# Will this change to a Trainium2 kernel pass its check?

The kernel runs 3 model parts in a row (pe, gru, lumina) on the 8 cores of one Trainium2 chip. It is written with Tile and Bass and kept as a source tree under src/, which a build step joins into one file. The check builds it, runs it in the instruction-level simulator with the race detector on, and compares the outputs with a reference. The source before the change passes.

## The change

~~~diff
--- a/src/pe/back.py
+++ b/src/pe/back.py
@@ -1,14 +1,16 @@
 from src.common.sems import Sems, close
+from src.common.warm import warm
 from src.lumina import load as l_load
 from src.lumina import mod
 from src.pe import ln_m, load, proj
 def section(tc, a, t, k, ins, stream, tk):
     nc = tc.nc
-    s = Sems(tc, "pb", own="h2 mv fin", pe="vt ct md pj fm tr", act="vec cs", dve="xa st ag fi fo hr", pool="gm bb ve rs xm")
+    s = Sems(tc, "pb", own="h2 mv fin", pe="vt ct md pj fm tr", act="vec cs", dve="xa st ag fi fo hr", pool="gm pp px bb ve rs xm")
     done = {}
     a.used.clear()
     with tc.tile_critical(name="pe_back", done=done):
         ln_m.vectors(nc, a, t, k, s, stream, tk)
+        warm(nc, a, t, 8)
         proj.project(nc, a, t, s, "g")
         proj.project(nc, a, t, s, "e")
         mod.turn_cond(nc, a, t, k, s, stream, tk)
@@ -34,6 +36,7 @@
         ln_m.normalize(nc, t, s, "e")
         ln_m.store(nc, a, t, s, nc.vector, "e")
         mod.add_bias(nc, a, t, s, stream, tk)
+        proj.prepare(nc, t, s, stream, tk)
         ln_m.prepare(nc, t, s)
         for own in "ge":
             ln_m.rstd(nc, t, k, s, own)
--- a/src/pe/front.py
+++ b/src/pe/front.py
@@ -3,9 +3,9 @@
 from src.lumina import load as l_load
 from src.pe import attention, ln_a, load, proj, qkv
 from src.pe import config as c
-PE = """H12 T0 H3 T1 H2 B K0 T2 Q0 V0 T3 V1 x0 y0 T4 c0 c1 c2 T5 K1 c3 c4 c5 Q1 T6 k0 q0 T7 k1 V2 x1 T8 q1 y1 V3 T9
+PE = """H12 c0 c1 c2 T0 c3 c4 c5 T1 B K0 T2 Q0 V0 T3 V1 x0 y0 T4 T5 K1 Q1 T6 k0 q0 T7 k1 V2 x1 T8 q1 y1 V3 T9
         K2 V4 k2 Q2 x2 q2 y2"""
-ACT = "T0 W T1 B K0 T2 Q0 D0 V0 T3 V1 D1 T4 c0 c1 c2 y0 T5 K1 c3 c4 c5 Q1 T6 T7 V2 T8 y1 V3 T9 K2 V4 Q2 y2"
+ACT = "D0 D1 c0 c1 c2 T0 c3 c4 c5 W T1 B K0 T2 Q0 V0 T3 V1 T4 y0 T5 K1 Q1 T6 T7 V2 T8 y1 V3 T9 K2 V4 Q2 y2"
 DVE = """S0 G0 S1 N0 G1 S2 N1 A W G2 S3 N2 G3 F0 S4 N3 G4 x0 y0 S5 N4 G5 X0 S6 N5 G6 S7 N6 G7 S8 N7 G8 S9 N8 G9 F1 x1 y1
          k0 q0 N9 X1 k1 q1 x2 k2 X2 Z y2 q2"""
 UNIT = {"K": lambda g: 2 * g, "Q": lambda g: 2 * g + 1}
@@ -16,7 +16,7 @@
 def section(tc, a, t, k, ins, stream):
     nc = tc.nc
     s = Sems(tc, "pf", own="ws fin", pe="bm tr ct pj rt nr pv st2 po fl", act="be ht cd cs qb nq vv ex",
-             dve="fr vec st ag hr t1 qc ro sq nk kb cl fm rc nd", pool="ve rs wo pp px")
+             dve="fr vec st ag hr t1 qc ro sq nk kb cl fm rc nd", pool="ve rs wo")
     done = {}
     a.used.clear()
     with tc.tile_critical(name="pe_front", done=done):
@@ -31,7 +31,7 @@
             elif op == "B":
                 ln_a.biases(nc, a, t, s, stream, tk)
             elif op == "H":
-                warm(nc, a, t, i, 7)
+                warm(nc, a, t, i, 1)
             elif op in "xy":
                 qkv.norms(nc, a, t, k, s, UNIT[NORM[op]](i))
             elif op == "c":
@@ -86,7 +86,6 @@
         tk["w_down"] = load.down(nc, t, ins, stream, 1)
         tk |= l_load.modulation(nc, t, ins, stream)
         proj.fold_scale(nc, t, s, stream, tk)
-        proj.prepare(nc, t, s, stream, tk)
         close(nc, a, s, done, "dve act pe pool")
     return tk
 
--- a/src/pe/ln_m.py
+++ b/src/pe/ln_m.py
@@ -79,6 +79,7 @@
             for f in range(2):
                 scale(nc, t, s, eng, 4 * f + j, t["h2T"][:, 4 * f + j, 96:160], a.bank_bf(3 - j // 2, 64, at=128 * (j % 2) + 64 * f))
 def prepare(nc, t, s):
+    s.px.wait(nc.gpsimd, 2)
     for own in "ge":
         s.bb.up(nc.gpsimd.tensor_tensor(out=t["bb_" + own][:, :], in0=bc(t, own, 2), in1=bc(t, own, 3), op=ALU.mult))
 def residual(nc, t, s):
--- a/src/pe/load.py
+++ b/src/pe/load.py
@@ -4,7 +4,8 @@
 VECS = (("pe_g_m", 0, 8), ("pe_b_m", 8, 8), ("pe_b_up", 16, 32))
 BC = ("pe_ls_a", "pe_b_o", "pe_ls_m", "pe_b_down")
 def first(nc, t, ins, stream):
-    k = {"w": [], "cs": []}
+    k = {"w": []}
+    k["cs"] = [x for j in range(2) for x in rope.load(stream, nc.scalar, ins[("pe_cos", "pe_sin")[j]], t["csrow"], j, ((0, 4), (512, 4), (1024, 2)))]
     sp, pool = nc.sync, nc.gpsimd
     x = ins["pe_x"].rearrange("(n p) d -> p n d", p=128)
     weights = {0: (1, "pe_w_k"), 1: (0, "pe_w_q"), 2: (2, "pe_w_v")}
@@ -13,8 +14,6 @@
         if i in weights:
             m, name = weights[i]
             k["w"].append(stream.load(sp, t["wraw"][:, m, :, :], ins[name].rearrange("(p j) n -> p j n", j=8)))
-        if i in (3, 4):
-            k["cs"] += rope.load(stream, sp, ins[("pe_cos", "pe_sin")[i - 3]], t["csrow"], i - 3, ((0, 4), (512, 4), (1024, 2)))
     k["gb"] = [stream.load(pool, t["gb_a"][:, j, :], ins[name].rearrange("(p j) -> p j", j=8)) for j, name in enumerate(("pe_g_a", "pe_b_a"))]
     k["bqk"] = [stream.load(pool, t["bqk"][:, j : j + 1], ins[name].rearrange("(p o) -> p o", o=1)) for j, name in enumerate(("pe_b_q", "pe_b_k"))]
     k["bv"] = stream.load(pool, t["bvraw"][:, :], ins["pe_b_v"][:].partition_broadcast(1))
@@ -22,9 +21,9 @@
 def own_rows(nc, t, ins, pid):
     g = ins["pe_x"][c.FIRST :, :].rearrange("(t s) d -> t s d", t=c.STEPS)
     for s in range(c.STEPS):
-        nc.scalar.dma_start(out=t["xo_g"][16 * s : 16 * s + 16, :], in_=g[s, bass.ds(pid * 16, 16), :])
+        nc.gpsimd.dma_start(out=t["xo_g"][16 * s : 16 * s + 16, :], in_=g[s, bass.ds(pid * 16, 16), :])
     for n in range(2):
-        nc.scalar.dma_start(out=t["xo_e"][64 * n : 64 * n + 64, :], in_=ins["pe_x"][bass.ds(pid * 64, 64), 512 * n : 512 * n + 512])
+        nc.gpsimd.dma_start(out=t["xo_e"][64 * n : 64 * n + 64, :], in_=ins["pe_x"][bass.ds(pid * 64, 64), 512 * n : 512 * n + 512])
 def second(nc, t, ins, stream, tk):
     k = {}
     for ticket in tk["w"] + tk["cs"] + tk["gb"] + tk["bqk"] + [tk["bv"]]:
--- a/src/pe/plan.py
+++ b/src/pe/plan.py
@@ -35,8 +35,6 @@
     "V": ("D", 14336, (128, 10, 192), BF),
     "bvrow": ("D", 18176, (1, 128), BF),
     "bvraw": ("D", 18432, (1, 128), BF),
-    "tmp_g": ("D", 4096, (96, 1024), F32),
-    "tmp_e": ("D", 25600, (128, 512), F32),
     "sq0": ("D", 25600, (128, 512), BF),
     "sq1": ("D", 26624, (128, 512), BF),
     "rope_tmp": ("D", 32768, (128, 2, 512), BF),
--- a/src/pe/proj.py
+++ b/src/pe/proj.py
@@ -12,11 +12,10 @@
         s.wo.up(nc.gpsimd.tensor_tensor(out=t["w_o"][:, ch, :], in0=t["w_o"][:, ch, :], in1=t["bc_g"][:, 0, :], op=ALU.mult))
 def prepare(nc, t, s, stream, tk):
     pool = nc.gpsimd
-    s.nr.wait(pool, 6)
     for ticket in tk["bc"] + tk["bc_e"]:
         stream.need(pool, ticket)
     for own in "ge":
-        tmp, xb = t["tmp_" + own][:, :], t["xb_" + own][:, :]
+        tmp, xb = t["bb_" + own][:, :], t["xb_" + own][:, :]
         s.pp.up(pool.tensor_tensor(out=tmp, in0=bc(t, own, 0), in1=bc(t, own, 1), op=ALU.mult))
         s.pp.wait(pool, s.pp.count())
         s.px.up(pool.tensor_tensor(out=xb, in0=t["xo_" + own][:, :], in1=tmp, op=ALU.add))
@@ -33,6 +32,7 @@
         s.pj.up(last)
 def add(nc, a, t, s, own, n=0):
     s.pj.wait(nc.vector, n + 1 if own == "g" else 3)
+    s.px.wait(nc.vector, 1 if own == "g" else 2)
     rows, cols = slice(0, OWN[own]), slice(512 * n, 512 * n + 512)
     xb = t["xb_" + own][:, cols]
     s.xa.up(nc.vector.tensor_tensor(out=xb, in0=a.bank(n if own == "g" else 2, rows=rows), in1=xb, op=ALU.add))
--- a/src/pe/qkv.py
+++ b/src/pe/qkv.py
@@ -25,18 +25,18 @@
 def table_block(nc, a, t, k, s, x):
     j, at, w, tile = block(x)
     s.cd.wait(nc.tensor, 2 * j + 2)
-    s.cs.wait(nc.tensor, x - 1)
     for n in range(w):
-        last = rope.transpose(nc, t["csdup"], j, tile + n, w, n, k.ident, a.bank(4 + x % 2, 128 * w))
+        last = rope.transpose(nc, t["csdup"], j, tile + n, w, n, k.ident, a.bank(2 + x, 128 * w))
     s.ct.up(last)
 def store_block(nc, a, t, s, x):
     j, at, w, _ = block(x)
     s.ct.wait(nc.scalar, x + 1)
-    s.cs.up(nc.scalar.copy(t[("cosT", "sinT")[j]][:, at : at + 128 * w], a.bank(4 + x % 2, 128 * w)))
+    s.cs.up(nc.scalar.copy(t[("cosT", "sinT")[j]][:, at : at + 128 * w], a.bank(2 + x, 128 * w)))
 def project(nc, a, t, s, m):
     col, at, n, _ = unit(m)
     s.ws.wait(nc.tensor, 8)
     s.ht.wait(nc.tensor, (at + n) // 128)
+    s.cs.wait(nc.tensor, m % 2 + 1)
     s.nk.wait(nc.tensor, (m - 2) // 2 + 1 if m > 1 and m % 2 == 0 else 0)
     s.nq.wait(nc.tensor, (m - 2) // 2 + 1 if m > 1 and m % 2 else 0)
     ps = a.bank(2 + m % 2, n)
@@ -111,6 +111,7 @@
     s.ws.wait(nc.tensor, 8)
     s.ht.wait(nc.tensor, 2 * v + 2)
     s.be.wait(nc.tensor, 3)
+    s.cs.wait(nc.tensor, v % 2 + 5)
     s.vv.wait(nc.tensor, v - 1)
     for i in range(2):
         ps = a.bank(6 + v % 2, 128, at=128 * i)
--- a/src/schedule.py
+++ b/src/schedule.py
@@ -22,7 +22,6 @@
     a.place(LUMINA_EARLY)
     a.place(GRU_PLAN)
     a.place(LUMINA_PLAN)
-    load.own_rows(nc, t, ins, nc.scalar.partition_id())
     nc.vector.memset(t["ones"][:, :], 1.0)
     nc.vector.memset(t["V"][:, :, 64:128], 1.0)
     k.early(nc)
@@ -30,6 +29,7 @@
     def before_mix():
         tk = front.section(tc, a, t, k, ins, stream)
         tc.no_sync_barrier()
+        load.own_rows(nc, t, ins, nc.gpsimd.partition_id())
         attention_true_max.again(tc, a, t, k)
         k.late(nc)
         return tk
~~~

## Review

The diff removes tmp_g and tmp_e from src/pe/plan.py and lets proj.prepare write bb_g and bb_e instead, in the later section of src/pe/back.py. Where do bb_g, bb_e, xb_g, xb_e, xo_g, xo_e, csrow, csdup and the bc tiles lie, and which tiles share their bytes?

~~~text
$ cat -n src/pe/plan.py | sed -n '1,80p'
1	from src.common.arena import BF, F32, I32
2	PLAN = {
3	    "x": ("A", 0, (128, 10, 1024), BF),
4	    "hT": ("A", 20480, (128, 8, 1280), BF),
5	    "wraw": ("A", 40960, (128, 3, 8, 128), BF),
6	    "wqkv": ("A", 47104, (128, 3, 8, 128), BF),
7	    "hrow0": ("A", 53248, (128, 1024), BF),
8	    "hrow1": ("A", 55296, (128, 1024), BF),
9	    "hrow2": ("D", 30720, (128, 1024), BF),
10	    "qk0": ("A", 57344, (128, 2, 1280), BF),
11	    "csrow": ("A", 62464, (128, 2, 10, 32), BF),
12	    "w_down": ("A", 0, (128, 32, 1024), BF),
13	    "w_up0": ("B", 0, (128, 8, 2048), BF),
14	    "w_up1": ("B", 32768, (128, 8, 2048), BF),
15	    "w_o": ("C", 0, (128, 8, 1024), BF),
16	    "csdup": ("D", 19456, (128, 2, 10, 128), BF),
17	    "vec": ("D", 3136, (128, 48), F32),
18	    "gain": ("D", 3328, (128, 8), F32),
19	    "bqk": ("D", 3872, (128, 2), BF),
20	    "gb_a": ("D", 3424, (128, 2, 8), BF),
21	    "mv": ("D", 3456, (128, 16, 2), F32),
22	    "rs": ("D", 3584, (128, 16), F32),
23	    "beff": ("D", 3648, (128, 4), F32),
24	    "raw": ("D", 3680, (128, 2, 12), F32),
25	    "ksm": ("D", 3776, (128, 8), F32),
26	    "fm": ("D", 3808, (128, 8), F32),
27	    "flag": ("D", 3840, (1, 1), I32),
28	    "fmx": ("D", 2912, (128, 2, 3), F32),
29	    "cosT": ("D", 4096, (128, 1280), BF),
30	    "sinT": ("D", 6656, (128, 1280), BF),
31	    "QA": ("D", 9216, (128, 1280), BF),
32	    "QB": ("D", 11776, (128, 1280), BF),
33	    "KA": ("D", 28160, (128, 1280), BF),
34	    "KB": ("D", 61440, (128, 1280), BF),
35	    "V": ("D", 14336, (128, 10, 192), BF),
36	    "bvrow": ("D", 18176, (1, 128), BF),
37	    "bvraw": ("D", 18432, (1, 128), BF),
38	    "tmp_g": ("D", 4096, (96, 1024), F32),
39	    "tmp_e": ("D", 25600, (128, 512), F32),
40	    "sq0": ("D", 25600, (128, 512), BF),
41	    "sq1": ("D", 26624, (128, 512), BF),
42	    "rope_tmp": ("D", 32768, (128, 2, 512), BF),
43	    "PT": ("D", 19456, (128, 3, 1024), BF),
44	    "nmx": ("D", 27648, (128, 10, 2), BF),
45	    "rc": ("D", 30720, (128, 2, 256), F32),
46	    "cl": ("D", 32768, (128, 2, 256), F32),
47	    "send_g": ("D", 34816, (128, 8, 96), BF),
48	    "send_e": ("D", 36352, (128, 8, 64), BF),
49	    "recv_g": ("D", 37376, (128, 8, 96), BF),
50	    "recv_e": ("D", 38912, (128, 8, 64), BF),
51	    "xo_g": ("D", 39936, (96, 1024), BF),
52	    "xo_e": ("D", 41984, (128, 512), BF),
53	    "bc_g": ("D", 43008, (128, 4, 1024), BF),
54	    "bc_e": ("D", 51200, (128, 4, 512), BF),
55	    "xb_g": ("D", 55296, (96, 1024), F32),
56	    "xb_e": ("D", 59392, (128, 512), F32),
57	    "h2T": ("D", 61440, (128, 8, 160), BF),
58	    "ones": ("D", 64000, (128, 128), BF),
59	    "vrow": ("D", 64256, (48, 128), BF),
60	    "hid": ("D", 4096, (128, 32, 160), BF),
61	    "bb_g": ("D", 19456, (96, 1024), F32),
62	    "bb_e": ("D", 23552, (128, 512), F32),
63	    "h2_g": ("D", 25600, (96, 1024), BF),
64	    "h2_e": ("D", 27648, (128, 512), BF),
65	    "y_g": ("D", 28672, (96, 1024), BF),
66	    "y_e": ("D", 30720, (128, 512), BF),
67	}
~~~

By the plan lines, bb_g at D 19456 to 23552 and bb_e to 25600 lie on csdup and PT; xo_g, xo_e, xb_g and xb_e share D with none of the plan's tiles. The hunks in src/pe/front.py reorder T, c and D, so what does each engine loop do?

~~~text
$ cat -n src/pe/front.py | sed -n '1,80p'
1	from src.common.sems import Sems, close
2	from src.common.warm import warm
3	from src.lumina import load as l_load
4	from src.pe import attention, ln_a, load, proj, qkv
5	from src.pe import config as c
6	PE = """H12 T0 H3 T1 H2 B K0 T2 Q0 V0 T3 V1 x0 y0 T4 c0 c1 c2 T5 K1 c3 c4 c5 Q1 T6 k0 q0 T7 k1 V2 x1 T8 q1 y1 V3 T9
7	        K2 V4 k2 Q2 x2 q2 y2"""
8	ACT = "T0 W T1 B K0 T2 Q0 D0 V0 T3 V1 D1 T4 c0 c1 c2 y0 T5 K1 c3 c4 c5 Q1 T6 T7 V2 T8 y1 V3 T9 K2 V4 Q2 y2"
9	DVE = """S0 G0 S1 N0 G1 S2 N1 A W G2 S3 N2 G3 F0 S4 N3 G4 x0 y0 S5 N4 G5 X0 S6 N5 G6 S7 N6 G7 S8 N7 G8 S9 N8 G9 F1 x1 y1
10	         k0 q0 N9 X1 k1 q1 x2 k2 X2 Z y2 q2"""
11	UNIT = {"K": lambda g: 2 * g, "Q": lambda g: 2 * g + 1}
12	NORM = {"x": "K", "y": "Q"}
13	def steps(order):
14	    for step in order.split():
15	        yield step[0], int(step[1:] or 0)
16	def section(tc, a, t, k, ins, stream):
17	    nc = tc.nc
18	    s = Sems(tc, "pf", own="ws fin", pe="bm tr ct pj rt nr pv st2 po fl", act="be ht cd cs qb nq vv ex",
19	             dve="fr vec st ag hr t1 qc ro sq nk kb cl fm rc nd", pool="ve rs wo pp px")
20	    done = {}
21	    a.used.clear()
22	    with tc.tile_critical(name="pe_front", done=done):
23	        tk = load.first(nc, t, ins, stream)
24	        nc.scalar.preload_act_table_set("natural_log_exp_and_others")
25	        tk |= load.second(nc, t, ins, stream, tk)
26	        for i in range(c.TILES):
27	            ln_a.rstd(nc, t, k, s, i)
28	        for op, i in steps(PE):
29	            if op == "T":
30	                ln_a.transpose(nc, a, t, k, s, i)
31	            elif op == "B":
32	                ln_a.biases(nc, a, t, s, stream, tk)
33	            elif op == "H":
34	                warm(nc, a, t, i, 7)
35	            elif op in "xy":
36	                qkv.norms(nc, a, t, k, s, UNIT[NORM[op]](i))
37	            elif op == "c":
38	                qkv.table_block(nc, a, t, k, s, i)
39	            elif op == "V":
40	                qkv.values(nc, a, t, s, i)
41	            elif op in "KQ":
42	                qkv.project(nc, a, t, s, UNIT[op](i))
43	            else:
44	                qkv.rotate(nc, a, t, k, s, UNIT[op.upper()](i))
45	        for op, i in steps(ACT):
46	            if op == "D":
47	                qkv.duplicate(nc, t, s, stream, tk, i)
48	            elif op == "W":
49	                ln_a.scale_weights(nc, t, s, stream, tk, nc.scalar, range(3))
50	            elif op == "T":
51	                ln_a.evacuate(nc, a, t, s, i)
52	            elif op == "B":
53	                ln_a.store_biases(nc, a, t, s, stream, tk)
54	            elif op == "c":
55	                qkv.store_block(nc, a, t, s, i)
56	            elif op == "V":
57	                qkv.store_values(nc, a, t, s, i)
58	            elif op == "y":
59	                qkv.store_norms(nc, a, t, s, 2 * i + 1)
60	            else:
61	                qkv.add_bias(nc, a, t, s, UNIT[op](i))
62	        for op, i in steps(DVE):
63	            if op == "S":
64	                ln_a.stats(nc, t, s, stream, tk, i)
65	            elif op == "G":
66	                ln_a.aggregate(nc, t, s, i)
67	            elif op == "N":
68	                ln_a.normalize(nc, t, s, i)
69	            elif op in "xy":
70	                qkv.square(nc, t, s, UNIT[NORM[op]](i))
71	            elif op == "X":
72	                qkv.store_norms(nc, a, t, s, 2 * i)
73	            elif op == "F":
74	                qkv.frame(nc, t, s, i)
75	            elif op == "Z":
76	                qkv.key_bound(nc, t, s)
77	            elif op == "A":
78	                ln_a.gain(nc, t, s, stream, tk)
79	            elif op == "W":
80	                ln_a.scale_weights(nc, t, s, stream, tk, nc.vector, range(3, 8))
~~~

Front issues c0 to c2 right after H12 on PE and c3 to c5 between T0 and T1, and D0 D1 c0 to c2 ahead of T0 on ACT, while prepare leaves its end. Its last lines at 81 to 92 were not shown by that range. In src/pe/qkv.py, changed by the diff, which banks and waits do table_block, project and rotate use?

~~~text
$ cat -n src/pe/qkv.py | sed -n '1,80p'
1	from concourse import mybir
2	from src.common import rope
3	from src.pe import config as c
4	AF = mybir.ActivationFunctionType
5	ALU = mybir.AluOpType
6	def unit(m):
7	    at, n = c.GROUPS[m // 2]
8	    return (0 if m % 2 else 1), at, n, ("QA", "QB") if m % 2 else ("KA", "KB")
9	def frame(nc, t, s, part):
10	    for name, half in ((("QA", 64), ("QB", 0)), (("KA", 64), ("KB", 0)))[part]:
11	        last = nc.vector.memset(t[name][half : half + 64, :], 0.0)
12	    s.fr.up(last)
13	    if part:
14	        s.fr.wait(nc.vector, 2)
15	        for name, row in (("KA", 64), ("KB", 0)):
16	            last = nc.vector.memset(t[name][row : row + 1, :], 1.0)
17	        s.fr.up(last)
18	def duplicate(nc, t, s, stream, tk, j):
19	    for ticket in tk["cs"][3 * j : 3 * j + 3]:
20	        stream.need(nc.scalar, ticket)
21	    for h in range(2):
22	        s.cd.up(rope.duplicate(nc, t["csrow"], t["csdup"], c.TILES, j, h))
23	def block(x):
24	    return x // 3, *((0, 4, 0), (512, 4, 4), (1024, 2, 8))[x % 3]
25	def table_block(nc, a, t, k, s, x):
26	    j, at, w, tile = block(x)
27	    s.cd.wait(nc.tensor, 2 * j + 2)
28	    s.cs.wait(nc.tensor, x - 1)
29	    for n in range(w):
30	        last = rope.transpose(nc, t["csdup"], j, tile + n, w, n, k.ident, a.bank(4 + x % 2, 128 * w))
31	    s.ct.up(last)
32	def store_block(nc, a, t, s, x):
33	    j, at, w, _ = block(x)
34	    s.ct.wait(nc.scalar, x + 1)
35	    s.cs.up(nc.scalar.copy(t[("cosT", "sinT")[j]][:, at : at + 128 * w], a.bank(4 + x % 2, 128 * w)))
36	def project(nc, a, t, s, m):
37	    col, at, n, _ = unit(m)
38	    s.ws.wait(nc.tensor, 8)
39	    s.ht.wait(nc.tensor, (at + n) // 128)
40	    s.nk.wait(nc.tensor, (m - 2) // 2 + 1 if m > 1 and m % 2 == 0 else 0)
41	    s.nq.wait(nc.tensor, (m - 2) // 2 + 1 if m > 1 and m % 2 else 0)
42	    ps = a.bank(2 + m % 2, n)
43	    for ch in range(c.K):
44	        last = nc.tensor.matmul(ps, lhsT=t["wqkv"][:, col, ch, :], rhs=t["hT"][:, ch, at : at + n], start=ch == 0, stop=ch == c.K - 1)
45	    s.pj.up(last)
46	def add_bias(nc, a, t, s, m):
47	    col, at, n, _ = unit(m)
48	    s.be.wait(nc.scalar, 2)
49	    s.pj.wait(nc.scalar, m + 1)
50	    s.qb.up(nc.scalar.activation(t["qk0"][:, col, at : at + n], a.bank(2 + m % 2, n), AF.Identity, bias=t["beff"][:, col : col + 1]))
51	def rotate(nc, a, t, k, s, m):
52	    col, at, n, _ = unit(m)
53	    s.qb.wait(nc.tensor, m + 1)
54	    s.cs.wait(nc.tensor, 6)
55	    s.t1.wait(nc.tensor, m - 1)
56	    s.rt.up(nc.tensor.matmul(a.bank(4 + m % 2, n), lhsT=k.rot, rhs=t["qk0"][:, col, at : at + n], start=True, stop=True))
57	def combine(nc, a, t, s, m):
58	    col, at, n, names = unit(m)
59	    cols = slice(at, at + n)
60	    q, tmp = t["qk0"][:, col, cols], t["rope_tmp"][:, m % 2, 0:n]
61	    s.cs.wait(nc.vector, 6)
62	    s.rt.wait(nc.vector, m + 1)
63	    s.t1.up(nc.vector.tensor_tensor(out=tmp, in0=a.bank(4 + m % 2, n), in1=t["sinT"][:, cols], op=ALU.mult))
64	    s.qc.up(nc.vector.tensor_tensor(out=q, in0=q, in1=t["cosT"][:, cols], op=ALU.mult))
65	    s.qc.wait(nc.vector, m + 1)
66	    for h, name in enumerate(names):
67	        rows = slice(64 * h, 64 * h + 64)
68	        s.ro.up(nc.vector.tensor_tensor(out=t[name][rows, cols], in0=q[rows], in1=tmp[rows], op=ALU.add))
69	MARGIN = 1 + 1 / 64
70	def square(nc, t, s, m):
71	    col, at, n, _ = unit(m)
72	    q = t["qk0"][:, col, at : at + n]
73	    s.qb.wait(nc.vector, m + 1)
74	    s.nr.wait(nc.vector, m - 1)
75	    s.sq.up(nc.vector.tensor_tensor(out=t[f"sq{m % 2}"][:, 0:n], in0=q, in1=q, op=ALU.mult))
76	def norms(nc, a, t, k, s, m):
77	    col, _, n, _ = unit(m)
78	    s.sq.wait(nc.tensor, m + 1)
79	    rhs = t[f"sq{m % 2}"][:, 0:n]
80	    if col:
~~~

Blocks 0 to 5 now take banks 2 to 7 and cs counts 1 to 6; rotate at 54 waits cs 6, while values and the end of norms were not in that range. Since xo must now live until src/pe/back.py, where do xo, warm and the bb tiles get used?

~~~text
$ grep -rnE '\("D", |"xo_|"bb_|warm\(|"csrow"|"xb_|def own_rows|own_rows\(' src
src/pe/proj.py:19:        tmp, xb = t["tmp_" + own][:, :], t["xb_" + own][:, :]
src/pe/proj.py:22:        s.px.up(pool.tensor_tensor(out=xb, in0=t["xo_" + own][:, :], in1=tmp, op=ALU.add))
src/pe/proj.py:37:    xb = t["xb_" + own][:, cols]
src/pe/mlp.py:39:    tmp = t["bb_" + own][:, cols]
src/pe/mlp.py:42:    s.y.up(nc.vector.tensor_tensor(out=t["y_" + own][:, cols], in0=t["xb_" + own][:, cols], in1=tmp, op=ALU.add))
src/pe/front.py:34:                warm(nc, a, t, i, 7)
src/pe/plan.py:9:    "hrow2": ("D", 30720, (128, 1024), BF),
src/pe/plan.py:11:    "csrow": ("A", 62464, (128, 2, 10, 32), BF),
src/pe/plan.py:16:    "csdup": ("D", 19456, (128, 2, 10, 128), BF),
src/pe/plan.py:17:    "vec": ("D", 3136, (128, 48), F32),
src/pe/plan.py:18:    "gain": ("D", 3328, (128, 8), F32),
src/pe/plan.py:19:    "bqk": ("D", 3872, (128, 2), BF),
src/pe/plan.py:20:    "gb_a": ("D", 3424, (128, 2, 8), BF),
src/pe/plan.py:21:    "mv": ("D", 3456, (128, 16, 2), F32),
src/pe/plan.py:22:    "rs": ("D", 3584, (128, 16), F32),
src/pe/plan.py:23:    "beff": ("D", 3648, (128, 4), F32),
src/pe/plan.py:24:    "raw": ("D", 3680, (128, 2, 12), F32),
src/pe/plan.py:25:    "ksm": ("D", 3776, (128, 8), F32),
src/pe/plan.py:26:    "fm": ("D", 3808, (128, 8), F32),
src/pe/plan.py:27:    "flag": ("D", 3840, (1, 1), I32),
src/pe/plan.py:28:    "fmx": ("D", 2912, (128, 2, 3), F32),
src/pe/plan.py:29:    "cosT": ("D", 4096, (128, 1280), BF),
src/pe/plan.py:30:    "sinT": ("D", 6656, (128, 1280), BF),
src/pe/plan.py:31:    "QA": ("D", 9216, (128, 1280), BF),
src/pe/plan.py:32:    "QB": ("D", 11776, (128, 1280), BF),
src/pe/plan.py:33:    "KA": ("D", 28160, (128, 1280), BF),
src/pe/plan.py:34:    "KB": ("D", 61440, (128, 1280), BF),
src/pe/plan.py:35:    "V": ("D", 14336, (128, 10, 192), BF),
src/pe/plan.py:36:    "bvrow": ("D", 18176, (1, 128), BF),
src/pe/plan.py:37:    "bvraw": ("D", 18432, (1, 128), BF),
src/pe/plan.py:38:    "tmp_g": ("D", 4096, (96, 1024), F32),
src/pe/plan.py:39:    "tmp_e": ("D", 25600, (128, 512), F32),
src/pe/plan.py:40:    "sq0": ("D", 25600, (128, 512), BF),
src/pe/plan.py:41:    "sq1": ("D", 26624, (128, 512), BF),
src/pe/plan.py:42:    "rope_tmp": ("D", 32768, (128, 2, 512), BF),
src/pe/plan.py:43:    "PT": ("D", 19456, (128, 3, 1024), BF),
src/pe/plan.py:44:    "nmx": ("D", 27648, (128, 10, 2), BF),
src/pe/plan.py:45:    "rc": ("D", 30720, (128, 2, 256), F32),
src/pe/plan.py:46:    "cl": ("D", 32768, (128, 2, 256), F32),
src/pe/plan.py:47:    "send_g": ("D", 34816, (128, 8, 96), BF),
(122 lines in all)
~~~

src/pe/mlp.py lines 39 to 42 reuse bb and xb; the list was cut, so other plans in D stay open. proj.add on the vector engine now waits px, set by proj.prepare in src/pe/back.py. What stands ahead of that prepare on the pool engine and of add on vector?

~~~text
$ cat -n src/pe/back.py | sed -n '1,75p'
1	from src.common.sems import Sems, close
2	from src.lumina import load as l_load
3	from src.lumina import mod
4	from src.pe import ln_m, load, proj
5	def section(tc, a, t, k, ins, stream, tk):
6	    nc = tc.nc
7	    s = Sems(tc, "pb", own="h2 mv fin", pe="vt ct md pj fm tr", act="vec cs", dve="xa st ag fi fo hr", pool="gm bb ve rs xm")
8	    done = {}
9	    a.used.clear()
10	    with tc.tile_critical(name="pe_back", done=done):
11	        ln_m.vectors(nc, a, t, k, s, stream, tk)
12	        proj.project(nc, a, t, s, "g")
13	        proj.project(nc, a, t, s, "e")
14	        mod.turn_cond(nc, a, t, k, s, stream, tk)
15	        mod.product(nc, a, t, s, stream, tk, range(6))
16	        ln_m.transpose(nc, a, t, k, s, "g")
17	        ln_m.fold_mix(nc, a, t, k, s)
18	        mod.product(nc, a, t, s, stream, tk, range(6, 12))
19	        ln_m.transpose(nc, a, t, k, s, "e")
20	        ln_m.store_vectors(nc, a, t, s)
21	        mod.silu(nc, a, t, s)
22	        for own in "ge":
23	            ln_m.store(nc, a, t, s, nc.scalar, own)
24	        for n in range(2):
25	            proj.add(nc, a, t, s, "g", n)
26	            ln_m.stats(nc, t, s, "g", n)
27	        ln_m.aggregate(nc, t, s, "g")
28	        proj.add(nc, a, t, s, "e")
29	        ln_m.stats(nc, t, s, "e")
30	        ln_m.aggregate(nc, t, s, "e")
31	        ln_m.normalize(nc, t, s, "g")
32	        ln_m.fold_out(nc, a, t, s)
33	        ln_m.store(nc, a, t, s, nc.vector, "g")
34	        ln_m.normalize(nc, t, s, "e")
35	        ln_m.store(nc, a, t, s, nc.vector, "e")
36	        mod.add_bias(nc, a, t, s, stream, tk)
37	        ln_m.prepare(nc, t, s)
38	        for own in "ge":
39	            ln_m.rstd(nc, t, k, s, own)
40	        s.pj.wait(nc.gpsimd, 3)
41	        s.gm.up(nc.gpsimd.memset(t["gh0"][:, :], 0.0))
42	        ln_m.residual(nc, t, s)
43	        s.pj.wait(nc.sync, 3)
44	        tk |= l_load.projections(nc, t, ins, stream)
45	        s.md.wait(nc.sync, 1)
46	        tk["w_down"] = load.down(nc, t, ins, stream, 0) + tk["w_down"]
47	        s.gm.wait(nc.sync, 1)
48	        s.bb.wait(nc.sync, 2)
49	        close(nc, a, s, done, "dve act pe pool", [(s.mv, ["modv", 3]), (s.h2, ["h2T", 0])])
~~~

prepare at the pool is issued after mod.add_bias; PE issues product range(6, 12) after ln_m.transpose of g, and vector normalizes g after add. If add_bias sits on pool and waits for that product, the cycle closes. Which engines and semaphores do the functions of src/lumina/mod.py use?

~~~text
$ grep -rnE 'def |nc\.|s\.[a-z0-9]+\.(wait|up)|pool|stream\.' src/lumina/mod.py
7:def turn_cond(nc, a, t, k, s, stream, tk):
8:    stream.need(nc.tensor, tk["cond"])
9:    s.ct.up(nc.tensor.transpose(a.bank_bf(6, 12), t["lvrow"][:, :], k.ident[0:12, 0:12]))
10:def product(nc, a, t, s, stream, tk, chunks):
11:    s.cs.wait(nc.tensor, 1)
13:        stream.need(nc.tensor, tk["w_mod"][ch // 4])
15:            last = nc.tensor.matmul(a.bank(7, c.W, rows=slice(32 * n, 32 * n + 1)), lhsT=t["condb"][:, ch : ch + 1], rhs=t["w_mod"][:, ch, c.W * n : c.W * n + c.W], start=ch == 0, stop=ch == c.K - 1)
17:        s.md.up(last)
18:def silu(nc, a, t, s):
19:    s.ct.wait(nc.scalar, 1)
20:    s.cs.up(nc.scalar.activation(t["condb"][:, :], a.bank_bf(6, 12), AF.Silu))
21:def add_bias(nc, a, t, s, stream, tk):
22:    s.md.wait(nc.vector, 1)
25:        stream.need(nc.vector, tk["b_mod"][n])
26:        s.mv.up(nc.vector.tensor_tensor(out=t["modv"][row, :], in0=a.bank(7, c.W, rows=row), in1=t["bmod"][row, :], op=ALU.add))
27:def gather(tc, t):
28:    every = tc.nc.dram_tensor("mod_all", [8, 3, c.W], F32)
31:def columns(nc, a, t, k, s, stream, ticket):
32:    stream.need(nc.tensor, ticket)
33:    s.mt.up(nc.tensor.transpose(a.bank(5, 72), t["modrow"][:, :], k.ident32[0:72, 0:72]))
34:def store_columns(nc, a, t, s):
35:    s.mt.wait(nc.vector, 1)
37:    nc.vector.tensor_copy(t["modT"][:, :], ps)
38:    nc.vector.tensor_copy(t["modb"][:, :], ps)
39:    s.mc.up(nc.vector.tensor_scalar(t["scaleT"][:, :], ps, 1.0, None, ALU.add))
~~~

add_bias waits and runs on vector, so it does not stand ahead of prepare on pool; product uses bank 7 and turn_cond bank 6. src/pe/back.py line 37 calls prepare in src/pe/ln_m.py, where the diff adds a px wait. Which engine runs each ln_m function, and which banks does each write?

~~~text
$ cat -n src/pe/ln_m.py | sed -n '10,89p'
10	        stream.need(nc.tensor, ticket)
11	    s.vt.up(nc.tensor.transpose(a.bank_bf(3, 48, at=64), t["vrow"][:, :], k.ident[0:48, 0:48]))
12	def store_vectors(nc, a, t, s):
13	    s.vt.wait(nc.scalar, 1)
14	    s.vec.up(nc.scalar.copy(t["vec"][:, :], a.bank_bf(3, 48, at=64)))
15	def mv(t, own):
16	    return t["mv"][0 : OWN[own], SLOT[own], :]
17	def rs(t, own):
18	    return t["rs"][0 : OWN[own], SLOT[own] : SLOT[own] + 1]
19	def stats(nc, t, s, own, n=0):
20	    s.xa.wait(nc.vector, n + 1 if own == "g" else 3)
21	    raw = t["raw"][0 : OWN[own], SLOT[own] - 10, 6 * n : 6 * n + 6]
22	    s.st.up(nc.vector.bn_stats(out=raw, in_=t["xb_" + own][:, 512 * n : 512 * n + 512]))
23	def aggregate(nc, t, s, own):
24	    parts = 2 if own == "g" else 1
25	    s.st.wait(nc.vector, 2 if own == "g" else 3)
26	    s.ag.up(nc.vector.bn_aggr(out=mv(t, own), in_=t["raw"][0 : OWN[own], SLOT[own] - 10, 0 : 6 * parts]))
27	    if own == "e":
28	        s.ag.wait(nc.vector, 2)
29	        s.fi.up(norm.fold_in(nc, mv(t, "e")))
30	def fold_mix(nc, a, t, k, s):
31	    s.fi.wait(nc.tensor, 1)
32	    s.fm.up(norm.fold_mix(nc, a.bank(3, 2), k.mix2, mv(t, "e")))
33	def fold_out(nc, a, t, s):
34	    s.fm.wait(nc.vector, 1)
35	    s.fo.up(nc.vector.tensor_copy(mv(t, "e"), a.bank(3, 2)))
36	    s.fo.wait(nc.vector, 1)
37	    s.fo.up(norm.fold_out(nc, mv(t, "e")))
38	def rstd(nc, t, k, s, own):
39	    if own == "g":
40	        s.ag.wait(nc.gpsimd, 1)
41	    else:
42	        s.fo.wait(nc.gpsimd, 2)
43	    s.rs.up(norm.rstd(nc, mv(t, own)[:, 1:2], rs(t, own), k.mhalf[0 : OWN[own], 0:1], c.EPS, s.ve, 1.0 if own == "g" else -1.0))
44	def normalize(nc, t, s, own):
45	    s.rs.wait(nc.vector, 1 if own == "g" else 2)
46	    s.hr.up(norm.normalize(nc, t["h2_" + own][:, :], t["xb_" + own][:, :], mv(t, own)[:, 0:1], rs(t, own)))
47	def transpose(nc, a, t, k, s, own):
48	    h = t["h2_" + own]
49	    if own == "g":
50	        s.hr.wait(nc.tensor, 1)
51	        for ch in range(c.K):
52	            ps = a.bank_bf(4 + ch // 5, 96, at=128 * (ch % 5))
53	            last = nc.tensor.transpose(ps, h[:, 128 * ch : 128 * ch + 128], k.ident[0:96, 0:96])
54	            if ch in (4, 7):
55	                s.tr.up(last)
56	    else:
57	        s.hr.wait(nc.tensor, 2)
58	        s.fo.wait(nc.tensor, 1)
59	        for j in range(4):
60	            last = nc.tensor.transpose(a.bank_bf(3 - j // 2, 128, at=128 * (j % 2)), h[:, 128 * j : 128 * j + 128], k.ident)
61	            if j % 2:
62	                s.tr.up(last)
63	def scale(nc, t, s, eng, ch, out, ps):
64	    g, b = t["vec"][:, ch : ch + 1], t["vec"][:, 8 + ch : 9 + ch]
65	    if eng is nc.scalar:
66	        s.h2.up(eng.activation(out, ps, AF.Identity, bias=b, scale=g))
67	    else:
68	        s.h2.up(eng.tensor_scalar(out, ps, g, b, ALU.mult, ALU.add))
69	def store(nc, a, t, s, eng, own):
70	    on_act = eng is nc.scalar
71	    s.vec.wait(eng, 1)
72	    if own == "g":
73	        s.tr.wait(eng, 2 if on_act else 1)
74	        for ch in range(5, 8) if on_act else range(5):
75	            scale(nc, t, s, eng, ch, t["h2T"][:, ch, 0:96], a.bank_bf(4 + ch // 5, 96, at=128 * (ch % 5)))
76	    else:
77	        s.tr.wait(eng, 4 if on_act else 3)
78	        for j in range(2, 4) if on_act else range(2):
79	            for f in range(2):
80	                scale(nc, t, s, eng, 4 * f + j, t["h2T"][:, 4 * f + j, 96:160], a.bank_bf(3 - j // 2, 64, at=128 * (j % 2) + 64 * f))
81	def prepare(nc, t, s):
82	    for own in "ge":
83	        s.bb.up(nc.gpsimd.tensor_tensor(out=t["bb_" + own][:, :], in0=bc(t, own, 2), in1=bc(t, own, 3), op=ALU.mult))
84	def residual(nc, t, s):
85	    for own in "ge":
86	        s.hr.wait(nc.gpsimd, 1 if own == "g" else 2)
87	        s.bb.wait(nc.gpsimd, 2)
88	        s.xm.up(nc.gpsimd.tensor_tensor(out=t["xb_" + own][:, :], in0=t["xb_" + own][:, :], in1=t["bb_" + own][:, :], op=ALU.add))
~~~

Those lines show rstd, prepare and residual on pool, with prepare first, so px waits there only on pool work; proj.prepare precedes the bb writes of ln_m.prepare, and banks 2 to 5 take transposes. In src/schedule.py own_rows moves to before_mix. Which plans are placed, and what runs between front, own_rows and back?

~~~text
$ cat -n src/schedule.py | sed -n '1,75p'
1	from src.common import exchange, order
2	from src.common.arena import BF, Arena
3	from src.common.consts import Consts
4	from src.common.first import to_first
5	from src.common.stream import Stream
6	from src.gru import out as gru_out
7	from src.gru import section as gru_section
8	from src.gru.plan import PLAN as GRU_PLAN
9	from src.lumina import mod, sections
10	from src.lumina import out as l_out
11	from src.lumina.plan import EARLY as LUMINA_EARLY
12	from src.lumina.plan import PLAN as LUMINA_PLAN
13	from src.pe import attention_true_max, back, front, load, mlp_section
14	from src.pe import out as pe_out
15	from src.pe.plan import PLAN as PE_PLAN
16	def run(tc, ins, outs):
17	    nc = tc.nc
18	    pid = nc.sync.partition_id()
19	    a = Arena(nc)
20	    k = Consts(tc, a)
21	    t = a.place(PE_PLAN)
22	    a.place(LUMINA_EARLY)
23	    a.place(GRU_PLAN)
24	    a.place(LUMINA_PLAN)
25	    load.own_rows(nc, t, ins, nc.scalar.partition_id())
26	    nc.vector.memset(t["ones"][:, :], 1.0)
27	    nc.vector.memset(t["V"][:, :, 64:128], 1.0)
28	    k.early(nc)
29	    stream = Stream(tc)
30	    def before_mix():
31	        tk = front.section(tc, a, t, k, ins, stream)
32	        tc.no_sync_barrier()
33	        attention_true_max.again(tc, a, t, k)
34	        k.late(nc)
35	        return tk
36	    tk = exchange.scatter(tc, [(t["recv_g"][:, :, :], t["send_g"][:, :, :]), (t["recv_e"][:, :, :], t["send_e"][:, :, :])], body=before_mix)
37	    back.section(tc, a, t, k, ins, stream, tk)
38	    every = mod.gather(tc, t)
39	    mlp_section.section(tc, a, t, k, ins, stream, tk, every)
40	    y0, y1 = pe_out.buffers(nc), gru_out.buffer(nc)
41	    to_first(tc, pe_out.sends_g(t, y0[0]), [y0[0][:, :]], "y0")
42	    exchange.gather(tc, t["hn_all"][:, :, :, :], t["hn_own"][:, :, :], "R p q i -> S p R q i", hold=True,
43	                    body=lambda: gru_section.section(tc, a, t, k, ins, stream, tk, every))
44	    to_first(tc, pe_out.sends_e(t, y0[1]) + gru_out.sends(t, y1), [y0[1][:, :], y1[:, :]], "y1")
45	    sections.attend(tc, a, t, k, stream, tk)
46	    exchange.scatter(tc, [(t["lrecv"][:, :, :, :], t["lsend"][:, :, :, :])], "R p n S i -> S p n R i")
47	    sections.project(tc, a, t, k, stream, tk)
48	    arrived = exchange.gather(tc, t["lh2_all"][:, :, :, :], t["lh2_own"][:, :, :], "R p q i -> S p R q i")
49	    for store in (*pe_out.store(nc, y0, outs[0], pid == 0), nc.sync.dma_start(out=outs[1][:, :], in_=y1[:, :], cond=pid == 0)):
50	        order.behind(tc, store, arrived, "output stores run beside lumina's MLP, not beside its exchanges")
51	    sections.feed_forward(tc, a, t, k, stream, tk)
52	    exchange.scatter(tc, [(t["lpr"][:, u, :], t[f"lps{u}"][:, :]) for u in range(2)], "R (S i) f -> S (R i) f")
53	    sections.finish(tc, a, t, k)
54	    l_out.send(tc, t)
55	    l_out.store(nc, t, outs[2])
~~~

Between front and back stand tc.no_sync_barrier, own_rows, attention_true_max.again, k.late and the scatter. Lines 43 and 44 of src/pe/back.py start l_load.projections after a wait for pj 3, which the diff keeps, while prepare now reads xo and bc in that section. Which src/lumina tiles lie in D, and which do its loads write?

~~~text
$ grep -rnE '\("D", |stream\.load\(|def (projections|modulation)' src/lumina
src/lumina/plan.py:4:    "modv": ("D", 14336, (65, 384), F32),
src/lumina/plan.py:5:    "bmod": ("D", 64512, (65, 384), BF),
src/lumina/plan.py:6:    "lvrow": ("D", 18688, (12, 128), BF),
src/lumina/plan.py:7:    "condb": ("D", 18944, (128, 12), BF),
src/lumina/plan.py:14:    "sinL": ("D", 18944, (128, 256), BF),
src/lumina/plan.py:15:    "modT": ("D", 15104, (128, 72), F32),
src/lumina/plan.py:16:    "scaleT": ("D", 15392, (128, 72), F32),
src/lumina/plan.py:17:    "modb": ("D", 15680, (128, 72), BF),
src/lumina/plan.py:18:    "lbias": ("D", 3904, (128, 16), F32),
src/lumina/plan.py:19:    "lgv": ("D", 3968, (128, 4), F32),
src/lumina/plan.py:20:    "lraw": ("D", 4000, (128, 12), F32),
src/lumina/plan.py:21:    "lmv": ("D", 4064, (128, 4), F32),
src/lumina/plan.py:22:    "lbv": ("D", 64512, (1, 192), BF),
src/lumina/plan.py:23:    "lwqkv": ("D", 31744, (128, 6, 576), BF),
src/lumina/plan.py:31:    "mod2": ("D", 4096, (128, 384), F32),
src/lumina/plan.py:32:    "mod3": ("D", 5632, (128, 384), F32),
src/lumina/plan.py:33:    "mod4": ("D", 7168, (128, 384), F32),
src/lumina/plan.py:34:    "mod5": ("D", 8704, (128, 384), F32),
src/lumina/plan.py:35:    "lt32": ("D", 10240, (128, 384), F32),
src/lumina/plan.py:36:    "lxm": ("D", 11776, (128, 384), F32),
src/lumina/plan.py:37:    "lh1": ("D", 13312, (128, 384), BF),
src/lumina/fold.py:25:def projections(nc, t, s, stream, tk):
src/lumina/load.py:3:def modulation(nc, t, ins, stream):
src/lumina/load.py:5:    k = {"cond": stream.load(sp, t["lvrow"][:, :], ins["lumina_cond"][0, :].rearrange("(c p) -> c p", p=128))}
src/lumina/load.py:6:    k["b_mod"] = [stream.load(sp, t["bmod"][32 * n : 32 * n + 1, :], ins["lumina_b_mod"][c.W * n : c.W * n + c.W].partition_broadcast(1)) for n in range(3)]
src/lumina/load.py:8:    k["w_mod"] = [stream.load(sp, t["w_mod"][:, 4 * m : 4 * m + 4, :], w[:, 4 * m : 4 * m + 4, :]) for m in range(3)]
src/lumina/load.py:10:def projections(nc, t, ins, stream):
src/lumina/load.py:14:        k["lqkv"].append(stream.load(sp, t["lwraw"][:, :, 192 * m : 192 * m + 192], ins[name].rearrange("(c p) n -> p c n", p=128)))
src/lumina/load.py:15:    k["lg"] = [stream.load(sp, t["lgrow"][row : row + 1, 64 * j : 64 * j + 64], ins[f"lumina_g_{x}n"][:].partition_broadcast(1))
src/lumina/load.py:20:    return {"lw_down": [stream.load(nc.sync, t["lw_down"][:, :, :], ins["lumina_w_down"].rearrange("(c p) n -> p c n", p=128))]}
src/lumina/load.py:26:            k["lw_gu"].append(stream.load(nc.sync, t[name][:, 6 * m : 6 * m + 6, :], w[:, 6 * m : 6 * m + 6, :]))
src/lumina/load.py:30:    k = {"lw_o": [stream.load(nc.sync, t["lw_oa"][:, 4 * m : 4 * m + 4, :], w[0:128, 4 * m : 4 * m + 4, :]) for m in range(2)]}
src/lumina/load.py:32:        k["lw_o"].append(stream.load(nc.sync, t["lw_ob"][64 * odd : 64 * odd + 64, :, :], w[128:192, odd::2, :]))
src/lumina/load.py:39:            k.append(stream.load(nc.sync, t[f"mod{j}"][32 * g : 32 * g + 32, :], flat[at : at + c.W].partition_broadcast(32)))
~~~

The D tiles of src/lumina start at 31744 or below, except bmod and lbv at 64512, and lwraw and lgrow are not in D there. The new back hunk issues warm after vectors, whose transpose fills bank 3. Which bank and operands does warm use, and how does src/common/rope.py write csrow and csdup?

~~~text
$ grep -rnE 'def (warm|load|duplicate|transpose|bank|bank_bf|need|wait|up)\b|bank|"ones"|csrow|dma_start|nc\.tensor|queue|assert|tensor_copy|scalar\.copy' src/common
src/common/norm.py:6:    return nc.tensor.matmul(ps, lhsT=mix, rhs=mv, start=True, stop=True)
src/common/warm.py:1:def warm(nc, a, t, n, bank=7, times=4):
src/common/warm.py:2:    ones = t["ones"][:, :].unsqueeze(1).broadcast_to([128, times, 128])
src/common/warm.py:4:        nc.tensor.matmul(a.bank(bank, 128 * times).rearrange("p (n c) -> p n c", n=times), lhsT=t["ones"][:, :], rhs=ones, start=True, stop=True)
src/common/arena.py:22:        self.pairs = [nc.alloc_psum_tensor(f"banks{2 * i}{2 * i + 1}", [128, 2 * BANK], F32) for i in range(4)]
src/common/arena.py:31:            assert offset % 32 == 0 and offset + size <= room, (name, offset, size, room)
src/common/arena.py:32:            assert name not in self.t, name
src/common/arena.py:35:    def bank(self, i, cols=BANK, rows=slice(0, 128), at=0):
src/common/arena.py:37:        assert start + cols <= 2 * BANK
src/common/arena.py:40:    def bank_bf(self, i, cols=2 * BANK, rows=slice(0, 128), at=0):
src/common/arena.py:41:        return self.bank(i, cols // 2, rows, at // 2).bitcast(BF)
src/common/stream.py:7:    def load(self, queue, out, in_):
src/common/stream.py:8:        key = str(queue.engine)
src/common/stream.py:14:            queue.wait_ge(sem, 16 * turn)
src/common/stream.py:15:        queue.dma_start(out=out, in_=in_).then_inc(sem, 16)
src/common/stream.py:18:    def need(self, engine, ticket):
src/common/consts.py:22:        nc.vector.tensor_copy(self.ident, i32[:, :])
src/common/consts.py:36:        nc.vector.tensor_copy(self.rot[:, 1::2], i32[:, 0::2])
src/common/consts.py:51:                nc.vector.tensor_copy(mix[:, w * j : w * j + w], mix[:, 0:w])
src/common/rope.py:3:def load(stream, queue, source, csrow, j, blocks):
src/common/rope.py:7:        tickets.append(stream.load(queue, csrow[:, j, tile : tile + w, :], src))
src/common/rope.py:10:def duplicate(nc, csrow, out, n, j, h):
src/common/rope.py:12:    return nc.scalar.copy(dst, csrow[:, j, :, :].unsqueeze(3).broadcast_to([128, n, 32, 2]))
src/common/rope.py:13:def transpose(nc, dup, j, tile, w, n, ident, ps):
src/common/rope.py:14:    return nc.tensor.matmul(ps[:, n :: w] if w > 1 else ps, lhsT=dup[:, j, tile, :], rhs=ident, start=True, stop=True, skip_group_check=True)
src/common/sems.py:12:    def up(self, inst, by=1):
src/common/sems.py:16:    def wait(self, engine, value):
src/common/sems.py:23:    banks = {}
src/common/sems.py:28:            bank = self.banks.setdefault((id(tc), engine), [])
src/common/sems.py:30:                if i == len(bank):
src/common/sems.py:31:                    bank.append(Sem(tc, f"{engine}_{i}"))
src/common/sems.py:32:                assert not hasattr(self, name), name
src/common/sems.py:33:                setattr(self, name, bank[i].rebase())
~~~

warm defaults to bank 7 and reads ones, so in src/pe/back.py it precedes product's bank 7 on PE. lwqkv ends at 31744 + 6 * 576 * 2 = 38656, below xo at 39936. In src/pe/ln_a.py, called by T, W and B, which banks and waits apply beside the c blocks?

~~~text
$ grep -rnE 'def |bank|\.wait\(|\.up\(' src/pe/ln_a.py
6:def gain(nc, t, s, stream, tk):
8:    s.vec.up(nc.vector.tensor_copy(t["gain"][:, :], t["gb_a"][:, 0, :]))
9:def biases(nc, a, t, s, stream, tk):
13:    s.ht.wait(pe, 2)
17:            pe.matmul(a.bank(1, 1, at=m), lhsT=t["wraw"][:, m, ch, :], rhs=b_a[:, ch : ch + 1], start=ch == 0, stop=ch == c.K - 1)
18:    row = a.bank(1, 128, rows=slice(0, 1), at=64)
21:    s.bm.up(pe.matmul(row, lhsT=t["ones"][0:1, 0:1], rhs=t["bvraw"][:, :], start=False, stop=True))
22:def store_biases(nc, a, t, s, stream, tk):
25:    s.bm.wait(nc.scalar, 1)
27:        s.be.up(nc.scalar.activation(t["beff"][:, m : m + 1], a.bank(1, 1, at=m), AF.Identity, bias=t["bqk"][:, m : m + 1]))
28:    s.be.up(nc.scalar.copy(t["bvrow"][:, :], a.bank(1, 128, rows=slice(0, 1), at=64)))
29:def scale_weights(nc, t, s, stream, tk, eng, chunks):
30:    s.vec.wait(eng, 1)
36:            s.ws.up(eng.activation(out, w, AF.Copy, scale=g))
38:            s.ws.up(eng.tensor_scalar(out, w, g, None, ALU.mult))
39:def stats(nc, t, s, stream, tk, i):
43:        s.st.up(nc.vector.bn_stats(out=raw[:, 6 * j : 6 * j + 6], in_=t["x"][:, i, 512 * j : 512 * j + 512]))
44:def aggregate(nc, t, s, i):
45:    s.st.wait(nc.vector, 2 * i + 2)
46:    s.ag.up(nc.vector.bn_aggr(out=t["mv"][:, i, :], in_=t["raw"][:, i % 2, :]))
47:def rstd(nc, t, k, s, i):
48:    s.ag.wait(nc.gpsimd, i + 1)
49:    s.rs.up(norm.rstd(nc, t["mv"][:, i, 1:2], t["rs"][:, i : i + 1], k.mhalf[:, 0:1], c.EPS, s.ve))
50:def normalize(nc, t, s, i):
51:    s.rs.wait(nc.vector, i + 1)
52:    s.tr.wait(nc.vector, i - 2)
53:    s.hr.up(norm.normalize(nc, t[f"hrow{i % 3}"][:, :], t["x"][:, i, :], t["mv"][:, i, 0:1], t["rs"][:, i : i + 1]))
54:def transpose(nc, a, t, k, s, i):
55:    s.hr.wait(nc.tensor, i + 1)
56:    s.ht.wait(nc.tensor, i - 1)
57:    s.be.wait(nc.tensor, 3 if i == 3 else 0)
58:    ps, h = a.bank_bf(i % 2), t[f"hrow{i % 3}"]
61:    s.tr.up(last)
62:def evacuate(nc, a, t, s, i):
63:    s.tr.wait(nc.scalar, i + 1)
64:    ps = a.bank_bf(i % 2).rearrange("p (c r) -> p c r", c=c.K)
65:    s.ht.up(nc.scalar.copy(t["hT"][:, :, 128 * i : 128 * i + 128], ps))
~~~

ln_a uses banks 0 and 1; B waits ht 2, which ACT raises in T1 after c5 has read its bank, so no c bank is touched. By src/schedule.py line 33, own_rows now precedes attention_true_max.again. Does that function write xo, or use bytes or engines that delay or spoil the rows kept for prepare?

~~~text
$ cat -n src/pe/attention_true_max.py | sed -n '1,70p'
1	from concourse import mybir
2	from src.common import attend
3	from src.pe import config as c
4	from src.pe.attention import AB, BLOCKS, PAIRS, PER, Q, head, slots
5	AF = mybir.ActivationFunctionType
6	CHUNKS = ((0, 512), (512, 512), (1024, 256))
7	def again(tc, a, t, k):
8	    with tc.If(tc.nc.values_load(t["flag"][0:1, 0:1], min_val=0, max_val=1) != 0, preferred_fallthrough_block=False):
9	        for b in range(len(BLOCKS)):
10	            maxima(tc.nc, a, t, k, b)
11	            block(tc.nc, a, t, b)
12	def maxima(nc, a, t, k, b):
13	    for i in range(2):
14	        at = BLOCKS[b] + 128 * i
15	        for h, x in enumerate(AB):
16	            for j, (key, w) in enumerate(CHUNKS):
17	                ps = a.bank(h, w)
18	                nc.tensor.matmul(ps, lhsT=t["Q" + x][head(h), at : at + 128], rhs=t["K" + x][head(h), key : key + w], start=True, stop=True)
19	                attend.maxima(nc, ps, t["fmx"][:, h, j : j + 1])
20	        attend.negate(nc, t["fmx"][:, :, :], t["nmx"][:, i, :])
21	        for h, x in enumerate(AB):
22	            row = slice(64 - 64 * h, 65 - 64 * h)
23	            ps = a.bank_bf(4 + h, 128, rows=row)
24	            nc.tensor.transpose(ps, t["nmx"][:, i, h : h + 1], k.ident)
25	            nc.vector.tensor_copy(t["Q" + x][row, at : at + 128], ps)
26	def block(nc, a, t, b):
27	    q, bank = slice(BLOCKS[b], BLOCKS[b] + Q), 2 + b % 2
28	    for n in range(PER):
29	        pair = PAIRS[n % 3]
30	        for kt in range(2):
31	            j = 2 * n + kt
32	            for h, x in enumerate(AB):
33	                nc.tensor.matmul(a.bank(pair + h, Q, at=Q * kt), lhsT=t["K" + x][:, 128 * j : 128 * j + 128], rhs=t["Q" + x][:, q], start=True, stop=True)
34	        p = t["PT"][:, n % 3, :]
35	        nc.scalar.activation(p, a.bank(pair, 1024), AF.Exp, scale=c.SCALE)
36	        for kt in range(2):
37	            j = 2 * n + kt
38	            for h in range(2):
39	                nc.tensor.matmul(a.bank(bank, Q, at=Q * h), lhsT=t["V"][:, j, 64 * h : 64 * h + 128], rhs=p[:, 512 * h + Q * kt : 512 * h + Q * kt + Q],
40	                                 start=j == 0 and h == 0, stop=j == c.TILES - 1, skip_group_check=True)
41	    for h in range(2):
42	        rc = t["rc"][head(h), 0, :]
43	        nc.vector.reciprocal(rc, a.bank(bank, Q, rows=head(1 - h), at=Q * h))
44	        out, cut = slots(t, b, h)
45	        attend.weigh(nc, out, cut(a.bank(bank, Q, rows=head(h), at=Q * h)), cut(rc))
~~~

Those lines show that again names fmx, nmx, QA to KB, V, PT and rc, and slots for its output, but not xo, bc or xb; they show no pool instruction by name. Do the reordered tables and the later prepare keep every access ordered?

## Verdict

1. The change moves the tables forward, own_rows behind front, and proj.prepare into back with bb as scratch.
2. Banks: c blocks take 2 to 7. project (2, 3) and values (6, 7) gain matching cs waits; rotate (4, 5) waits cs 6. T and B use 0 and 1, and B waits ht 2, raised by ACT after c5. norms' bank was not read; it waits sq, set after qb, which follows c5 on ACT.
3. Order: table_block on PE waits for cd, raised by D0 and D1 on ACT, and store_block on ACT waits for ct; T0 precedes c3 on both engines. No cycle was found.
4. bb: pp orders the sum, and ln_m.prepare waits px 2 before overwriting. PT and csdup lie there, but bb was already first written at this place on pool.
5. xb: add waits px 1 or 2. prepare stands ahead of rstd on pool; add_bias is on vector, so px cannot wait on add.
6. xo at D 39936 to 43008 shares no pe or lumina D tile read; again does not name it. gh0's memset follows prepare on pool.
7. warm in back fills bank 7 before product on PE, and product restarts it.
8. Open: the GRU plan, exchange, Stream's ring for the scalar queue, and how tile_critical waits for the own_rows transfer; likely as for the old DMA. The heaviest risk is xo's later life, and it likely holds.

Forecast: passes.

## The check

~~~text
tile_stack_pe_gru_lumina.py: 47 modules, 2072 lines
Relative error of output 0 in the simulator: 3.132e-03
Relative error of output 1 in the simulator: 4.552e-03
Relative error of output 2 in the simulator: 4.995e-03
1 passed
~~~

## What the pass rests on

The check answered that the changed kernel passes, with relative errors of 3.132e-03, 4.552e-03 and 4.995e-03. There is a px wait on vector in proj.add and one on pool in ln_m.prepare. What do prepare, project and add in src/pe/proj.py read, write and wait for, and does pj imply px?

~~~text
$ cat -n src/pe/proj.py | sed -n '1,40p'
1	from concourse import mybir
2	from src.pe import config as c
3	ALU = mybir.AluOpType
4	OWN = {"g": 96, "e": 128}
5	def bc(t, own, j):
6	    return t["bc_" + own][0 : OWN[own], j, :]
7	def fold_scale(nc, t, s, stream, tk):
8	    s.ro.wait(nc.gpsimd, 12)
9	    stream.need(nc.gpsimd, tk["bc"][0])
10	    for ch in range(c.K):
11	        stream.need(nc.gpsimd, tk["w_o"][ch // 4])
12	        s.wo.up(nc.gpsimd.tensor_tensor(out=t["w_o"][:, ch, :], in0=t["w_o"][:, ch, :], in1=t["bc_g"][:, 0, :], op=ALU.mult))
13	def prepare(nc, t, s, stream, tk):
14	    pool = nc.gpsimd
15	    for ticket in tk["bc"] + tk["bc_e"]:
16	        stream.need(pool, ticket)
17	    for own in "ge":
18	        tmp, xb = t["bb_" + own][:, :], t["xb_" + own][:, :]
19	        s.pp.up(pool.tensor_tensor(out=tmp, in0=bc(t, own, 0), in1=bc(t, own, 1), op=ALU.mult))
20	        s.pp.wait(pool, s.pp.count())
21	        s.px.up(pool.tensor_tensor(out=xb, in0=t["xo_" + own][:, :], in1=tmp, op=ALU.add))
22	def project(nc, a, t, s, own):
23	    if own == "g":
24	        for n in range(2):
25	            for ch in range(8):
26	                last = nc.tensor.matmul(a.bank(n, rows=slice(0, 96)), lhsT=t["recv_g"][:, ch, :], rhs=t["w_o"][:, ch, 512 * n : 512 * n + 512], start=ch == 0, stop=ch == 7)
27	            s.pj.up(last)
28	    else:
29	        for ch in range(8):
30	            for n in range(2):
31	                last = nc.tensor.matmul(a.bank(2, rows=slice(64 * n, 64 * n + 64)), lhsT=t["recv_e"][:, ch, :], rhs=t["w_o"][:, ch, 512 * n : 512 * n + 512], start=ch == 0, stop=ch == 7)
32	        s.pj.up(last)
33	def add(nc, a, t, s, own, n=0):
34	    s.pj.wait(nc.vector, n + 1 if own == "g" else 3)
35	    s.px.wait(nc.vector, 1 if own == "g" else 2)
36	    rows, cols = slice(0, OWN[own]), slice(512 * n, 512 * n + 512)
37	    xb = t["xb_" + own][:, cols]
38	    s.xa.up(nc.vector.tensor_tensor(out=xb, in0=a.bank(n if own == "g" else 2, rows=rows), in1=xb, op=ALU.add))
~~~

pj is raised on PE from recv and w_o, so it says nothing of pool's xb writes at line 21; line 35 alone names px in add. Per the docs, does the unwritten-read check speak before the race detector?

~~~text
$ grep -rnE '[Rr]ace ?([Cc]ondition|detect)|happens.before|vector clock|uninitialized' docs
(library or docs, not printed)
~~~

Whether the unwritten-read check speaks first was not shown. What does the run report when proj.add loses its px wait?

The px wait in proj.add guards xb_g and xb_e: pool writes them in proj.prepare, now in the same section, and vector reads and overwrites them in add. The pj wait orders vector behind PE's matmuls, which do not wait for pool's sum. Without px, vector's add has no order behind pool's write, so the race detector should report a RaceCondition on xb_g. If vector also runs early, the check on unwritten bytes likely speaks first.

~~~diff
--- a/src/pe/proj.py
+++ b/src/pe/proj.py
@@ -32,7 +32,6 @@
         s.pj.up(last)
 def add(nc, a, t, s, own, n=0):
     s.pj.wait(nc.vector, n + 1 if own == "g" else 3)
-    s.px.wait(nc.vector, 1 if own == "g" else 2)
     rows, cols = slice(0, OWN[own]), slice(512 * n, 512 * n + 512)
     xb = t["xb_" + own][:, cols]
     s.xa.up(nc.vector.tensor_tensor(out=xb, in0=a.bank(n if own == "g" else 2, rows=rows), in1=xb, op=ALU.add))
~~~

The build should succeed and the run should fail with a data race: a RaceCondition between pool's write of xb_g at src/pe/proj.py line 21 and vector's add on xb_g.

~~~text
tile_stack_pe_gru_lumina.py: 47 modules, 2071 lines
E   concourse.bass_interp.WorkerRaceCondition: Worker process crashed during simulation: 1 (exit code 1), 2 (exit code 1), 3 (exit code 1), 4 (exit code 1), 5 (exit code 1), 6 (exit code 1), 7 (exit code 1), 8 (exit code 1)
E   Worker 1 raised bass_rust.RaceCondition: Single-core race (core 0)
E   READ(timed_kernel/xb_g_158) without proper synchronization with prior op WRITE(timed_kernel/xb_g_158) which is Pool instruction #51, but this READ is only synchronized with Pool instructions through #41.
E   Prior Instruction I-2013 :  PL TensorTensor wait:S[DMASW0_88]>=16 out=[dt.float32@timed_kernel/xb_g_158_set:[[1024, 96], [1, 1024]]] in=[dt.bfloat16@timed_kernel/xo_g_154_set:[[1024, 96], [1, 1024]], dt.float32@timed_kernel/bb_g_164_set:[[1024, 96], [1, 1024]]] op=AluOpType.add  update:S[pool_2]++1 layer=timed_kernel
E   Current Instruction I-1962 : DVE TensorTensor wait:S[Activation_88]>=24 out=[dt.float32@timed_kernel/xb_g_158_set:[[1024, 96], [1, 512]]] in=[dt.float32@banks01_set:[[1024, 96], [1, 512]], dt.float32@timed_kernel/xb_g_158_set:[[1024, 96], [1, 512]]] op=AluOpType.add  update:S[dve_0]++1 layer=timed_kernel
E   Prior WRITE AP: PhysicalAccessPattern(ap=[[1024, 96], [1, 1024]], offset=0, dtype=dt.float32, dynamic_ap_info=None, memref='timed_kernel/xb_g_158', memsetref='timed_kernel/xb_g_158_set', shape_register=None, bass_ap=None)
E   Current READ AP: PhysicalAccessPattern(ap=[[1024, 96], [1, 512]], offset=0, dtype=dt.float32, dynamic_ap_info=None, memref='timed_kernel/xb_g_158', memsetref='timed_kernel/xb_g_158_set', shape_register=None, bass_ap=None)
E   Shadow view of prior WRITE:746
E   Shadow view of current READ:754
E   Prior Instruction Traceback:
E     File "test_sim_stack_pe_gru_lumina.py", line 1161, in test_tile_stack_pe_gru_lumina
E       _rtest()
E     File "test_sim_stack_pe_gru_lumina.py", line 867, in test_tile_stack_pe_gru_lumina
E       _ret = tile_stack_pe_gru_lumina_kernel(tc, ins, outs)
E     File "src/main.py:8, in tile_stack_pe_gru_lumina_kernel
E       schedule__run(tc, ins, outs)
E     File "src/schedule.py:37, in schedule__run
E       pe_back__section(tc, a, t, k, ins, stream, tk)
E     File "src/pe/back.py:39, in pe_back__section
E       pe_proj__prepare(nc, t, s, stream, tk)
E     File "src/pe/proj.py:21, in pe_proj__prepare
E       s.px.up(pool.tensor_tensor(out=xb, in0=t["xo_" + own][:, :], in1=tmp, op=pe_proj__ALU.add))
E   Current Instruction Traceback:
E     File "test_sim_stack_pe_gru_lumina.py", line 1161, in test_tile_stack_pe_gru_lumina
E       _rtest()
E     File "test_sim_stack_pe_gru_lumina.py", line 867, in test_tile_stack_pe_gru_lumina
E       _ret = tile_stack_pe_gru_lumina_kernel(tc, ins, outs)
E     File "src/main.py:8, in tile_stack_pe_gru_lumina_kernel
E       schedule__run(tc, ins, outs)
E     File "src/schedule.py:37, in schedule__run
E       pe_back__section(tc, a, t, k, ins, stream, tk)
E     File "src/pe/back.py:27, in pe_back__section
E       pe_proj__add(nc, a, t, s, "g", n)
E     File "src/pe/proj.py:37, in pe_proj__add
E       s.xa.up(nc.vector.tensor_tensor(out=xb, in0=a.bank(n if own == "g" else 2, rows=rows), in1=xb, op=pe_proj__ALU.add))
E   caused by RuntimeError: in instruction I-1962: OpDebugInfo(OpDebugInfoData { op_name: None, tensorizer_id: None, filename: Some("tile_stack_pe_gru_lumina.py"), lineno: Some(782), bass_funcname: Some("pe_proj__add"), kernel_name: Some("test_tile_stack_pe_gru_lumina:timed_kernel"), 
E   (The other workers' errors are in this exception's `raised`, and on stderr.)
1 failed
~~~

## Why

The change moves proj.prepare from src/pe/front.py into src/pe/back.py, so pool writes xb_g and xb_e in the same section in which vector's proj.add reads and overwrites them. Semaphore px, raised by pool at each of these writes and awaited in add, orders the two for xb_g: the changed kernel passed, and with that one wait removed worker 1 reported a RaceCondition, add's read of xb_g being synchronized with pool through #41 while the write was #51. The runs do not isolate xb_e, the table banks, the move of own_rows or the px wait in src/pe/ln_m.py.

The kernel passed with pool's sums written to xb in the earlier section and no px wait in add, and with them written in add's own section and add waiting for px; with them written there and no such wait, it failed.

Read before the verdict: src/pe/plan.py:1-80, src/pe/front.py:1-80, src/pe/qkv.py:1-80, src/pe/back.py:1-75, src/pe/ln_m.py:10-89, src/schedule.py:1-75, src/pe/attention_true_max.py:1-70.
